# Will this change to a Trainium2 kernel pass its check?

The kernel runs 4 model parts in a row (falcon, t5enc, olmo, t5dec) on the 8 cores of one Trainium2 chip. It is written with Tile and Bass and kept as a source tree under src/, which a build step joins into one file. The check builds it, runs it in the instruction-level simulator with the race detector on, and compares the outputs with a reference. The source before the change passes.

## The change

~~~diff
--- a/src/common/exchange.py
+++ b/src/common/exchange.py
@@ -121,9 +121,10 @@
     def _settled(self, group, count, sources):
         if count:
             self.cc.wait_inc(group.slot, count, acquire_for_writing=sources, block_collective=True)
-    def settle_all(self):
+    def settle_all(self, but=()):
         for name in self.groups:
-            self.settle(name)
+            if name not in but:
+                self.settle(name)
     def forget(self, name, inst):
         for trigger in self.sent[name]:
             every = mybir.DependencyQuery.ANY_SYNC
--- a/src/common/handover.py
+++ b/src/common/handover.py
@@ -9,8 +9,8 @@
     ex.broadcast(name, x, src, BY_SENDER, group)
 def tokens_to_all(ex, name, x, src, group=None):
     ex.broadcast(name, x, src, SPREAD, group)
-def own_tokens(ex, name, own, src):
-    ex.exchange(name, own, src, TOKENS)
+def own_tokens(ex, name, own, src, group=None):
+    ex.exchange(name, own, src, TOKENS, group)
 def own_columns(engine, out, x, pid):
     engine.tensor_copy(out, x[:, bass.ds(pid * CW, CW)])
 def on_rank0(tc, engine, emit):
--- a/src/olmo/stages.py
+++ b/src/olmo/stages.py
@@ -22,10 +22,10 @@
     first_loads(s)
     make_constants(s)
     s.const.make("identf", "causal", "onesf")
-def load_ahead(s, keys_values):
+def load_ahead(s, keys):
     s.stream.load([half_load(s, 4), half_load(s, 5)], gate=[s.prog.next_x.behind])
-    keys_values()
-    s.wo_load = wo_load(s)
+    keys()
+    s.stream.load([wo_load(s)])
     ffn_tiles(s)
 def start(s):
     s.x, s.xown = s.prog.next_x.rows, s.prog.next_x.own
@@ -76,6 +76,7 @@
     rotate(s, k[1], "k", 1, s.kr[1])
     project(s, v[0], "w_v", 0, range(0, 4))
     send_statistics(s)
+    s.ex.settle_all(but=["sends"])
     project(s, v[0], "w_v", 0, range(4, KD))
     s.nc.scalar.copy(s.v[0][:], v[0][:])
 def send_mix(s, i, mt):
@@ -85,7 +86,7 @@
     act, dve = s.nc.scalar.copy, s.nc.vector.tensor_copy
     fill("squares")
     qk_scales(s)
-    load_ffn(s, [s.wo_load, *s.gu_loads[:2]], s.ssq_all[:])
+    load_ffn(s, s.gu_loads[:2], s.ssq_all[:])
     kh = [scale_keys(s, i, s.kr[i]) for i in range(NT)]
     qh = [scale_queries(s, i, s.qr[i]) for i in range(NT)]
     open_scores(s, 0)
@@ -120,22 +121,24 @@
     probs_T(s, 1)
     mt = mix_heads(s, 1)
     send_mix(s, 1, mt)
-    s.ex.settle("rows")
     make_late_constants(s)
-def output_projection(s, fill):
+def output_projection(s, fill, values, stores):
     s.ys = []
     x_part(s, 0)
     fill("mixed")
     for i in range(NT):
         s.ys.append(o_project(s, i))
-        s.ex.broadcast(f"y{i}", s.y_all[i][:], s.ys[i][:], BY_SENDER, group="sends")
-    s.ex.arrive("y0")
-    load_ffn(s, s.gu_loads[2:], s.y_all[0][:])
+        s.ex.exchange(f"y{i}", s.y_all[i][:], s.ys[i][:], BY_SENDER, group="sends")
+    load_ffn(s, s.gu_loads[2:6], s.y_all[0][:])
+    values()
+    s.stream.load(s.gu_loads[6:8])
+    stores()
+    s.stream.load(s.gu_loads[8:])
     for one in s.down_loads:
         s.stream.load([one])
     s.plan.leave(0)
     fill("rows")
-def hidden(s, share):
+def hidden(s):
     act, dve = s.nc.scalar.copy, s.nc.vector.tensor_copy
     y_norm(s, 0)
     for q, evac in enumerate((act, act, dve, dve)):
@@ -144,11 +147,9 @@
     gate_up_open(s, early)
     gate_up(s, early, range(0, 2), slice(0, P))
     x_part(s, 1)
-    s.ex.arrive("y1", hold=True)
     y_norm(s, 1)
     for q, evac in enumerate((act, act, dve, dve)):
         y_part(s, 1, q, evac)
-    share()
     gate_up(s, early, range(0, 2), slice(P, T))
     gate_up_open(s, late)
     gate_up(s, late, range(0, 2))
--- a/src/schedule.py
+++ b/src/schedule.py
@@ -13,13 +13,12 @@
     ("t5enc", t5enc.hidden, ("olmo", olmo.load_half), ("t5dec", t5dec.load_source)),
     ("olmo", olmo.early),
     ("t5enc", t5enc.rows),
-    ("olmo", olmo.load_ahead, ("t5dec", t5dec.load_keys_values)),
-    ("t5enc", t5enc.last_stores),
+    ("olmo", olmo.load_ahead, ("t5dec", t5dec.load_keys)),
     ("olmo", olmo.queries_keys_values),
     ("olmo", olmo.attention, ("t5dec", t5dec.fill)),
-    ("olmo", olmo.output_projection, ("t5dec", t5dec.fill)),
+    ("olmo", olmo.output_projection, ("t5dec", t5dec.fill), ("t5dec", t5dec.load_values), ("t5enc", t5enc.last_stores)),
     ("t5dec", t5dec.early),
-    ("olmo", olmo.hidden, ("t5dec", t5dec.share)),
+    ("olmo", olmo.hidden),
     ("t5dec", t5dec.early_rest),
     ("olmo", olmo.down_and_rows, ("t5dec", t5dec.fill)),
     ("t5dec", t5dec.load_behind_x),
--- a/src/t5dec/config.py
+++ b/src/t5dec/config.py
@@ -20,15 +20,15 @@
 UNITS_OLMO = dict(
     squares="T0.5.7 T1.4.6 T2.5.7 T3.4.6",
     mixed="K0.6",
-    rows="K1.4 V0.5 V1.4",
-    last="A0 K2.3 V2.0",
+    rows="K1.4 K2.5 K3.4",
+    last="A0 V0.3 V1.0",
 )
-UNITS_A = "K3"
-UNITS_B = "V3 X0 K4 G0 K5"
-UNITS_C = ("V4", "K6 K7 V5")
+UNITS_A = "V2"
+UNITS_B = "V3 X0 G0 *4"
+UNITS_C = ("K4", "K5 K6 K7 V4 V5")
 UNITS_X = ("v6 w6", "v7 w7", "", "")
 WARM_K, WARM_V = 1, 2
 WARM_MIX2, WARM_U2 = 13, 7
 DESC_BUSY, DESC_FREE = 1024, 8192
-DOWN_FIRST, DOWN_REST = (4,), (0, 1, 2, 3, 5, 6, 7)
+DOWN_AHEAD, DOWN_BEHIND = (0, 1, 2), (3, 4, 5, 6, 7)
 
--- a/src/t5dec/plan.py
+++ b/src/t5dec/plan.py
@@ -1,13 +1,13 @@
 from src.common.arena import Plan
 from src.common.config import CW, D, KB, KD, P
 from src.common.stream import by_rows, one_row
-from src.t5dec.config import DOWN_FIRST, DOWN_REST, FL, RT
+from src.t5dec.config import DOWN_AHEAD, FL, RT
 SBUF = {
     **{f"{name}{n}": 76 + 4 * n for n in range(4) for name in ("mem", "memT")},
     **{f"memT{n}": 4 * n - 16 for n in range(4, RT)},
     "wck": 56, "wcv": 64, "kT": 72, "v": 176,
     "wv": 152, "wq": 160, "wk": 168, "wo": 195, "wcq": 180, "g_a_row": 16, "g_c_row": 203, "g_m_row": 203.5,
-    "x_squares": 52, "mix1_all": 136, "u1_all": 140, "u2_all": 144, "mix2_all": 188, "outg": 132, "hid_all": 56,
+    "x_squares": 52, "mix1_all": 136, "u1_all": 140, "u2_all": 144, "mix2_all": 188, "outg": 176, "hid_all": 56,
     "wco": 92, "wg0": 100, "wu0": 105, "wg1": 110, "wu1": 115,
     "wg2": 160, "wu2": 165, "wg3": 170, "wu3": 152,
     **{f"wd{n}": at for n, at in enumerate((20, 22.5, 25, 27.5, 120, 157, 0, 2.5))},
@@ -34,9 +34,9 @@
 def first_loads(st):
     return row(st, "g_a", D) + row(st, "g_c", CW) + row(st, "g_m", CW)
 def next_loads(st):
-    return square(st, "wco") + ffn(st, 0) + ffn(st, 1) + w_down(st, DOWN_FIRST)
+    return square(st, "wo") + square(st, "wcq") + square(st, "wco") + ffn(st, 0)
 def last_loads(st):
-    return ffn(st, 2) + ffn(st, 3) + w_down(st, DOWN_REST)
+    return ffn(st, 1) + ffn(st, 2) + ffn(st, 3) + w_down(st, DOWN_AHEAD)
 def ffn(st, n):
     slots = lambda src: by_rows(st.ins[src])[:, 4 * n : 4 * n + 4, :]
     return [st.filled(f"{name}{n}", [P, 4, FL], slots(src)) for name, src in (("wg", "w_gate"), ("wu", "w_up"))]
--- a/src/t5dec/project.py
+++ b/src/t5dec/project.py
@@ -37,6 +37,6 @@
     for m in range(2):
         ps = st.bank("x2n", [P, P], n=m)
         st.nc.tensor.transpose(ps[:], xT[:, m, :], st.const.identf[:])
-        st.nc.vector.tensor_copy(out=cols[:, m, :], in_=ps[:])
+        st.copied = st.nc.vector.tensor_copy(out=cols[:, m, :], in_=ps[:])
     return xn
 
--- a/src/t5dec/stages.py
+++ b/src/t5dec/stages.py
@@ -5,13 +5,13 @@
 from src.common.pe import accumulate, project_T
 from src.common.program import Layer
 from src.t5dec.config import (
-    DESC_BUSY, DESC_FREE, HALF, KF, RT, S, T, UNITS_A, UNITS_B, UNITS_C, UNITS_OLMO, WARM_K, WARM_MIX2, WARM_U2, WARM_V,
-    half,
+    DESC_BUSY, DESC_FREE, DOWN_BEHIND, HALF, KF, RT, S, T, UNITS_A, UNITS_B, UNITS_C, UNITS_OLMO, WARM_K, WARM_MIX2, WARM_U2,
+    WARM_V, half,
 )
 from src.t5dec.cross import cross_attention
 from src.t5dec.ffn import down_matmuls, ffn_banks, ffn_hidden, ffn_matmuls
 from src.t5dec.memory import OWN_TILES, share_tiles, units
-from src.t5dec.plan import UNIT_BANKS, first_loads, last_loads, mem, next_loads, plan, square
+from src.t5dec.plan import UNIT_BANKS, first_loads, last_loads, mem, next_loads, plan, square, w_down
 from src.t5dec.project import gained_residual, project_residual, residual_by_token, square_row
 from src.t5dec.selfatt import (
     act_copy, broadcast_tokens, dve_scaled, self_mix, self_probT, self_qk, self_scores, self_softmax, self_v,
@@ -27,28 +27,27 @@
         project_T(self.nc, out, weight, x, then=self.ex.forget_all, **how)
 def load_source(st, n):
     st.stream.load(mem(st, n), desc=DESC_BUSY)
-def load_keys_values(st):
+def load_keys(st):
     st.tile("kT", [P, 2, S])
     st.tile("v", [P, RT, CW])
-    st.stream.load(mem(st, OWN_TILES - 1) + square(st, "wck") + square(st, "wcv"), desc=DESC_BUSY)
+    st.stream.load(mem(st, OWN_TILES - 1) + square(st, "wck"))
+def load_values(st):
+    st.stream.load(square(st, "wcv"))
 def fill(st, place):
     units(st, UNITS_OLMO[place])
-def share(st):
-    share_tiles(st, range(OWN_TILES))
 def early(st):
     st.stream.load(first_loads(st) + square(st, "wv"), desc=DESC_FREE)
 def early_rest(st):
     st.stream.load(square(st, "wq") + square(st, "wk"), desc=DESC_FREE)
-    st.stream.load(square(st, "wo") + square(st, "wcq"), desc=DESC_BUSY)
 def load_behind_x(st):
     st.stream.load(next_loads(st), gate=st.prog.next_x.rows, desc=DESC_BUSY)
-def open_block(st):
+def landing_zones(st):
     names = ("mix1_all", "u1_all", "u2_all")
     st.mix1_all, st.u1_all, st.u2_all = (st.tile(name, [P, KD, T]) for name in names)
     st.mix2_all = st.tile("mix2_all", [P, 2, KD, HALF])
     st.rows1, st.rows2 = (st.tile(name, [N_CORES, T], F32) for name in ("rows1", "rows2"))
     st.arriving = [st.mix1_all, st.u1_all, st.rows1, st.mix2_all, st.u2_all, st.rows2]
-    st.ex.open(16, st.arriving)
+    st.ex.land(*st.arriving)
 def flat(t):
     return t[:].rearrange("p k t -> p (k t)")
 def part(t, n):
@@ -69,10 +68,11 @@
     pT, rq = self_v(st, lambda: self_probT(st, prob, sums))
     st.keep_warm(WARM_V, 0)
     mix1 = self_mix(st, pT, rq)
-    open_block(st)
-    st.ex.exchange("mix1", flat(st.mix1_all), flat(mix1), SPREAD, group="mix1")
+    landing_zones(st)
+    st.ex.exchange("self", flat(st.mix1_all), flat(mix1), SPREAD, group="sends")
+    share_tiles(st, range(OWN_TILES))
     units(st, UNITS_B)
-    st.ex.settle("mix1")
+    st.ex.settle("sends")
     def send_u1(m, u):
         if m == 1:
             st.ex.exchange("u1", flat(st.u1_all), flat(u), SPREAD)
@@ -84,6 +84,7 @@
     st.ex.exchange("q1", st.rows1[:], square_row(st, "o", sq1)[:], ROWS)
     st.x1g = gained_residual(st, "x1g", st.x1, g_m)
     units(st, UNITS_C[1])
+    st.ex.settle("shared")
 def cross(st):
     st.stream.load(last_loads(st), gate=[st.u1_all[:]], desc=DESC_FREE)
     cross_attention(st, st.u1_all, st.rows1, lambda a, mix2: st.ex.exchange(
@@ -95,6 +96,7 @@
     x2, sq2 = project_residual(st, "co", "wco", parts, st.x1, st.x1g, st.t["g_m"], send_u2)
     st.ex.exchange("q2", st.rows2[:], square_row(st, "co", sq2)[:], ROWS)
     st.x2n = residual_by_token(st, x2)
+    st.stream.load(w_down(st, DOWN_BEHIND), after=st.copied, desc=DESC_BUSY)
     st.keep_warm(WARM_U2, 3)
 def feed_forward(st):
     st.hid_all = st.tile("hid_all", [P, KF, T])
--- a/src/t5enc/config.py
+++ b/src/t5enc/config.py
@@ -10,7 +10,7 @@
 N_SN, N_PB, N_PT = 2, 4, 8
 N_XY = 3
 N_HID = 4
-N_OUT = 4
+N_SEND = 3
 SSQ_GROUPS = ((0,), (1,), (2, 3), (4, 5))
 N_NEXT = 2
 def input_shard_spec():
--- a/src/t5enc/ffn.py
+++ b/src/t5enc/ffn.py
@@ -4,7 +4,7 @@
 from src.common.handover import columns_to_all, own_tokens, store_rows, to_rank0
 from src.common.norms import times_rows
 from src.common.pe import accumulate, project_T, turns
-from src.t5enc.config import NF, NT, N_NEXT, N_OUT
+from src.t5enc.config import NF, NT, N_NEXT, N_SEND
 from src.t5enc.oproj import ffn_columns, ssq_group
 def gate_up(e, i, j, bank):
     weight = lambda k, half: (e.w_g, e.w_u)[half][k // 8][:, k % 8, block(j)]
@@ -15,7 +15,7 @@
 def gelu(e, g, gu):
     return e.nc.scalar.activation(out=g[:], in_=gu[:, 0:P], func=ACTF.Gelu_apprx_tanh)
 def multiplied(e, i, j, g, gu):
-    return e.nc.vector.tensor_tensor(e.hid[i % 3][:, block(j)], g[:], gu[:, P : 2 * P], ALU.mult)
+    return e.nc.vector.tensor_tensor(e.hid[i % N_SEND][:, block(j)], g[:], gu[:, P : 2 * P], ALU.mult)
 def ffn_up(e, i, j):
     bank = e.next_bank()
     gate_up(e, i, j, bank)
@@ -31,7 +31,7 @@
         ("pe", NF): [*e.w_g, *e.w_u, e.xy[i]],
         ("dve", NF): [*banks, e.rb2[i % 2]],
         ("act", NF): [],
-        ("mul", NF): [*e.gu, *e.gl, e.hid[i % 3]],
+        ("mul", NF): [*e.gu, *e.gl, e.hid[i % N_SEND]],
     }
     if i + 1 < NT:
         done["mul", 3] = [e.ssq[ssq_group(i + 1)], e.sst[(i + 1) % 2]]
@@ -49,7 +49,7 @@
 def send_hid(e, i):
     land = e.hid_all[i] = e.tile(f"hid_all{i}", [P, 8, NF * P])
     e.ex.land(land)
-    e.ex.broadcast(f"hid{i}", land[:], e.hid[i % 3][:], BY_SENDER)
+    e.ex.broadcast(f"hid{i}", land[:], e.hid[i % N_SEND][:], BY_SENDER, group=f"hidden{i % N_SEND}")
     e.nc.gpsimd.nop()
     e.ex.forget(f"hid{i}", e.ex.arrive(f"hid{i}"))
 def down(e, i, lo, hi):
@@ -60,15 +60,15 @@
     forget = lambda inst: e.ex.forget(f"hid{i}", inst)
     accumulate(nc, bank[:, lo:hi], pairs, start=False, then=forget, skip_group_check=True)
     copy = nc.vector.tensor_copy if i == NT - 1 and hi == CW else nc.scalar.copy
-    copy(e.outp[i % N_OUT][:, lo:hi], bank[:, lo:hi])
+    copy(e.outp[i][:, lo:hi], bank[:, lo:hi])
 def send_out(e, i, lo, hi):
-    src = e.outp[i % N_OUT][:, lo:hi]
+    src = e.outp[i][:, lo:hi]
     if lo == 0:
         e.rows[i] = e.tile(f"rows{i}", [P, 8, CW])
         e.ex.land(e.rows[i])
     if i < N_NEXT:
-        columns_to_all(e.ex, f"rows{i}", e.rows[i][:], src)
-        own_tokens(e.ex, f"own{i}", e.own[:, i, :], src)
+        columns_to_all(e.ex, f"rows{i}", e.rows[i][:], src, group="rows")
+        own_tokens(e.ex, f"own{i}", e.own[:, i, :], src, group="rows")
     else:
         piece = (src, lambda rank: e.rows[i][:, rank, lo:hi])
         to_rank0(e.ex, {f"rows{i}": range(8)}, [piece], wait=hi == CW, group="rows")
--- a/src/t5enc/plan.py
+++ b/src/t5enc/plan.py
@@ -3,7 +3,7 @@
 from src.common.config import BF16, CW, D, F32, KB, KD, P, block
 from src.common.stream import Load, by_blocks, by_rows
 from src.t5enc.config import (
-    DH, FC, HEADS, NB, NF, NT, N_HID, N_NEXT, N_OUT, N_PB, N_PT, N_SN, N_XY, SSQ_GROUPS, STRIP, T,
+    DH, FC, HEADS, NB, NF, NT, N_HID, N_NEXT, N_PB, N_PT, N_SEND, N_SN, N_XY, SSQ_GROUPS, STRIP, T,
 )
 SBUF = dict(
     w_g=0,
@@ -35,7 +35,7 @@
     for names, size in (
         (("gu0", "gu1", "gu2"), 4 * P), (("gl0", "gl1", "gl2"), 2 * P), (("rb2_0", "rb2_1"), 4 * P),
         (("hid0", "hid1", "hid2"), 10 * P), (("sst0", "sst1"), 512),
-        ([f"outp{n}" for n in range(N_OUT)], 2 * CW),
+        ([f"outp{n}" for n in range(NT)], 2 * CW),
     ):
         for name in names:
             fixed[name], at = at, at + size
@@ -95,5 +95,5 @@
     e.pb, e.pt = e.tiles("pb", N_PB, [P, T]), e.tiles("pt", N_PT, [P, T])
 def ffn_tiles(e):
     e.gu, e.gl, e.rb2 = e.tiles("gu", 3, [P, 2 * P]), e.tiles("gl", 3, [P, P]), e.tiles("rb2_", 2, [P, P], F32)
-    e.hid, e.outp, e.sst = e.tiles("hid", 3, [P, NF * P]), e.tiles("outp", N_OUT, [P, CW]), e.tiles("sst", 2, [P, 256])
+    e.hid, e.outp, e.sst = e.tiles("hid", N_SEND, [P, NF * P]), e.tiles("outp", NT, [P, CW]), e.tiles("sst", 2, [P, 256])
 
--- a/src/t5enc/stages.py
+++ b/src/t5enc/stages.py
@@ -6,7 +6,7 @@
 from src.common.planner import dve_us
 from src.common.program import Layer
 from src.t5enc.attention import attend, normalize, scores, softmax, transpose_mix, transpose_p
-from src.t5enc.config import DH, NF, NT, N_NEXT, T
+from src.t5enc.config import DH, NF, NT, N_NEXT, N_SEND, T
 from src.t5enc.ffn import down, ffn_unit, ffn_up, send_hid, send_out, store_out
 from src.t5enc.oproj import ffn_columns, ffn_row, ffn_row_on_pool, ffn_stats, project_o, residual_t, send_xy
 from src.t5enc.plan import (
@@ -45,7 +45,7 @@
         own_columns(e.nc.gpsimd, e.xs[:, i, :], e.x[i], e.prog.pid(e.nc.gpsimd))
 def attention(e):
     attention_tiles(e)
-    e.ex.open(49, [*e.mix, *e.xy, *e.ssq, e.own])
+    e.ex.open(67, [*e.mix, *e.xy, *e.ssq, e.own])
     attention_banks(e)
     e.ring = e.banks(RINGS["attention"])
     e.s = [e.bank("s", [P, 1024], n=n) for n in range(2)]
@@ -156,6 +156,8 @@
     def unit(i):
         if i == 1:
             ffn_row(e, i)
+        if i >= N_SEND:
+            e.ex.settle(f"hidden{i % N_SEND}")
         ffn_unit(e, i)
         if i + 1 < NT:
             ffn_stats(e, i + 1)
~~~

## Review

The diff alters settle_all in src/common/exchange.py and drops the settling of "rows" in src/olmo/stages.py. The question: which semaphore does a group own, and what do open and broadcast do?

~~~text
$ cat -n src/common/exchange.py | sed -n '1,80p'
1	from contextlib import ExitStack
2	import concourse.bass as bass
3	from concourse import mybir
4	from src.common.config import CHIP, ENG, N_CORES
5	from src.common.routes import ARMS, address, mask_of, rank_of
6	BY_SENDER = dict(repeat="R p f -> S p R f")
7	ROWS = dict(repeat="R p f -> S (R p) f")
8	SPREAD = dict(repeat="R (i j) f -> S (R i) (j f)", sizes={"i": 16, "j": 8})
9	TOKENS = dict(rearrange="R (S t) c -> S (t R) c")
10	TOKENS_STACKED = dict(rearrange="R (S t) c -> S (R t) c")
11	TOKENS_BY_SENDER = dict(rearrange="R (S t) c -> S t R c")
12	OWN_SENDS = "own sends"
13	class Group:
14	    def __init__(self, slot):
15	        self.slot, self.due, self.sources = slot, dict.fromkeys(range(N_CORES), 0), {r: [] for r in range(N_CORES)}
16	class Exchange:
17	    def __init__(self, tc):
18	        self.tc, self.cc = tc, None
19	    def open(self, slots, landing, alternate=False):
20	        self.close()
21	        self.landing, self.block = [t[:] for t in landing], ExitStack()
22	        self.cc = self.block.enter_context(
23	            self.tc.collective(
24	                replica_groups=CHIP, sems=slots, shared_outs=self.landing, alternate_barrier_sems=alternate
25	            )
26	        )
27	        self.slots, self.owed, self.groups, self.sent = {}, {}, {}, {}
28	    def close(self):
29	        if self.cc is not None:
30	            self.settle_all()
31	            assert len(self.slots) == len(self.cc.sems) and not self.owed, (len(self.slots), list(self.owed))
32	            self.block.close()
33	            self.cc = None
34	    def land(self, *tiles):
35	        self.landing.extend(t[:] for t in tiles)
36	    def slot(self, name):
37	        if name not in self.slots:
38	            assert len(self.slots) < len(self.cc.sems), f"{name}: the block has {len(self.slots)} semaphores"
39	            self.slots[name] = self.cc.sems[len(self.slots)]
40	        return self.slots[name]
41	    def _group(self, name):
42	        if name not in self.groups:
43	            self.groups[name] = Group(self.slot(("settled", name)))
44	        return self.groups[name]
45	    def _owe(self, name, rank, count, aps):
46	        counts, zones = self.owed.setdefault(name, (dict.fromkeys(range(N_CORES), 0), []))
47	        counts[rank] += count
48	        zones.extend(ap for ap in aps if not any(ap is one for one in zones))
49	    def broadcast(self, name, dst, src, pattern, group=None):
50	        one = group and self._group(group)
51	        count = self.cc.remote_dma_broadcast_einops(
52	            dst, src, remote_sem=self.slot(name), local_sem=one.slot if one else None, **pattern
53	        )
54	        trigger = self.cc.last_trigger.ins
55	        self.sent.setdefault(name, []).append(trigger)
56	        self.tc.add_to_no_dep_group(OWN_SENDS, trigger)
57	        for rank in range(N_CORES):
58	            self._owe(name, rank, count, [dst])
59	            if one:
60	                one.due[rank] += self.tc.nc.gpsimd.remote_dma_broadcast_local_sem_inc
61	                one.sources[rank].append(src)
62	    def send(self, plan, group=None, then=None, engines=(ENG.Pool,), forget=False):
63	        one, seen = group and self._group(group), set()
64	        steps = {rank: plan(rank) for rank in range(N_CORES)}
65	        for rank, sends in steps.items():
66	            for name, moves in sends:
67	                self.slot(name)
68	                for lanes, _, dsts in moves:
69	                    for to, dst in dsts:
70	                        self._owe(name, to, len(lanes), [dst])
71	        for arm in self.tc.SwitchCoreId(list(engines), n=ARMS):
72	            rank = rank_of(arm)
73	            for name, moves in steps[rank]:
74	                transfers, taken = [], 0
75	                for lanes, src, dsts in moves:
76	                    mask = mask_of(lanes)
77	                    assert not mask & taken, (name, rank, lanes)
78	                    taken |= mask
79	                    to = []
80	                    for core, dst in dsts:
~~~

Lines 28 to 43 show that close settles every group and asserts that the count of used slots equals the opened count; a group takes one slot of its own. Settle itself was beyond line 80. The question: what do settle, settle_all, arrive and exchange reset or wait for, given the diff's new use of settle_all(but)?

~~~text
$ cat -n src/common/exchange.py | sed -n '80,159p'
80	                    for core, dst in dsts:
81	                        rid, pnc = address(arm, core, mask)
82	                        to.append(bass.Dst(dst, rid=rid, pnc=pnc, write_sem=self.slot(name).sem))
83	                    transfers.append(bass.RemoteDMATransfer(dma_engine_mask=mask, srcs=[src], dsts=to))
84	                    if one and rank not in seen:
85	                        one.sources[rank].append(src)
86	                sent = self.cc.remote_dma_fused(transfers, local_sem=one.slot if one else None)
87	                if forget:
88	                    self.tc.declare_no_dep(sent.ins, group=OWN_SENDS, reason="no bytes in common with them")
89	                if one and rank not in seen:
90	                    one.due[rank] += taken.bit_count()
91	            seen.add(rank)
92	            if then:
93	                then(rank)
94	    def arrive(self, name, aps=None, hold=False):
95	        counts, zones = self.owed.pop(name)
96	        assert len(set(counts.values())) == 1, (name, counts)
97	        return self.cc.wait_inc(
98	            self.slot(name), counts[0], acquire=zones if aps is None else aps, block_collective=hold
99	        )
100	    def arrive_at(self, rank, name, aps):
101	        return self.cc.wait_inc(self.slot(name), self.owed[name][0][rank], acquire=aps)
102	    def forget_owed(self, names):
103	        for name in names:
104	            self.owed.pop(name, None)
105	    def exchange(self, name, dst, src, pattern, group=None):
106	        self.broadcast(name, dst, src, pattern, group)
107	        return self.arrive(name)
108	    def settle(self, name):
109	        group = self.groups[name]
110	        due, group.due = group.due, dict.fromkeys(range(N_CORES), 0)
111	        sources, group.sources = group.sources, {r: [] for r in range(N_CORES)}
112	        if len(set(due.values())) == 1:
113	            every = []
114	            for ap in (ap for r in range(N_CORES) for ap in sources[r]):
115	                if not any(ap is one for one in every):
116	                    every.append(ap)
117	            self._settled(group, due[0], every)
118	        elif any(due.values()):
119	            for arm in self.tc.SwitchCoreId([ENG.Pool], n=ARMS):
120	                self._settled(group, due[rank_of(arm)], sources[rank_of(arm)])
121	    def _settled(self, group, count, sources):
122	        if count:
123	            self.cc.wait_inc(group.slot, count, acquire_for_writing=sources, block_collective=True)
124	    def settle_all(self):
125	        for name in self.groups:
126	            self.settle(name)
127	    def forget(self, name, inst):
128	        for trigger in self.sent[name]:
129	            every = mybir.DependencyQuery.ANY_SYNC
130	            self.tc.declare_no_dep(inst.ins, trigger, query=every, reason="the arrivals cover this core's own block")
131	        return inst
132	    def forget_all(self, inst):
133	        self.tc.declare_no_dep(inst.ins, group=OWN_SENDS, reason="the arrivals cover this core's own block")
134	        return inst
~~~

Settle, lines 108 to 123, takes the sum due, zeroes it and then waits for it; sources are acquired for writing there, and exchange, lines 105 to 107, arrives at once. The hunks of src/olmo/stages.py drop a settle of "rows" and change the order of loads. The question: which sources, groups and stages stand around these hunks?

~~~text
$ cat -n src/olmo/stages.py | sed -n '14,93p'
14	from src.olmo.spreads import gain_rows, make_constants, make_late_constants, spread_angles, spread_gains
15	class Decoder(Layer):
16	    def __init__(self, prog):
17	        super().__init__(prog, "olmo", plan())
18	        self.w = {}
19	def load_half(s, n):
20	    s.stream.load([half_load(s, n)])
21	def early(s):
22	    first_loads(s)
23	    make_constants(s)
24	    s.const.make("identf", "causal", "onesf")
25	def load_ahead(s, keys_values):
26	    s.stream.load([half_load(s, 4), half_load(s, 5)], gate=[s.prog.next_x.behind])
27	    keys_values()
28	    s.wo_load = wo_load(s)
29	    ffn_tiles(s)
30	def start(s):
31	    s.x, s.xown = s.prog.next_x.rows, s.prog.next_x.own
32	    s.nc.scalar.preload_act_table_set("natural_log_exp_and_others")
33	    s.xT = s.tile("xT", [P, KD, T])
34	    s.stat, s.rsc = s.tile("stat", [P, 4], F32), s.tile("rsc", [P, 4], F32)
35	    s.qT, s.kT = s.tile("qT", [P, H, T]), s.tile("kT", [P, H, T])
36	    s.v = [s.tile(f"v{i}", [P, CW]) for i in range(NT)]
37	    s.sm = [s.tile(f"sm{i}", [P, 8], F32) for i in range(NT)]
38	    s.sc, s.pr, s.pn, s.pts, s.x2ps, s.yn, s.gu, s.fs, s.gu_fresh = {}, {}, {}, {}, {}, {}, {}, {}, set()
39	    s.qr = [s.tile(f"qr{i}", [P, CW], F32) for i in range(NT)]
40	    s.kr = [s.tile(f"kr{i}", [P, CW], F32) for i in range(NT)]
41	def landing_zones(s):
42	    s.ssq_all = s.tile("ssq_all", [4 * N_CORES, P], F32)
43	    s.mix_all = [s.tile(f"mix_all{i}", [P, N_CORES, H, P]) for i in range(NT)]
44	    s.y_all = [s.tile(f"y_all{i}", [P, N_CORES, YW], F32) for i in range(NT)]
45	    s.y_own = [s.tile(f"y_own{i}", [P, YW], F32) for i in range(NT)]
46	    part = lambda i, n: s.tile(f"part_all{i}_{n}", [P, 512], key=f"part_all{i}", plus=n * KB)
47	    s.part_all = [[part(i, n) for n in range(4)] for i in range(NT)]
48	    s.ex.land(s.ssq_all, *s.mix_all, *s.y_all, *s.y_own, *s.part_all[0], *s.part_all[1])
49	def queries_keys_values(s):
50	    start(s)
51	    transpose_x(s, 0)
52	    q = [s.bank("q", [P, CW], n=0)]
53	    project(s, q[0], "w_q", 0, range(0, 8))
54	    spread_angles(s)
55	    spread_gains(s)
56	    gain_rows(s)
57	    transpose_x(s, 1)
58	    v = s.vps = [s.bank("v", [P, CW], n=i) for i in range(NT)]
59	    project(s, q[0], "w_q", 0, range(8, KD))
60	    sum_squares(s, q[0], 0, 0)
61	    for i in range(NT):
62	        rope_tables(s, i, "q", s.gq)
63	        rope_tables(s, i, "k", s.gk)
64	    landing_zones(s)
65	    rotate(s, q[0], "q", 0, s.qr[0])
66	    q.append(s.bank("q", [P, CW], n=1))
67	    project(s, q[1], "w_q", 1)
68	    sum_squares(s, q[1], 1, 0)
69	    rotate(s, q[1], "q", 1, s.qr[1])
70	    k = [s.bank("k", [P, CW], n=i) for i in range(NT)]
71	    project(s, k[0], "w_k", 0)
72	    sum_squares(s, k[0], 0, 1)
73	    rotate(s, k[0], "k", 0, s.kr[0])
74	    project(s, k[1], "w_k", 1)
75	    sum_squares(s, k[1], 1, 1)
76	    rotate(s, k[1], "k", 1, s.kr[1])
77	    project(s, v[0], "w_v", 0, range(0, 4))
78	    send_statistics(s)
79	    project(s, v[0], "w_v", 0, range(4, KD))
80	    s.nc.scalar.copy(s.v[0][:], v[0][:])
81	def send_mix(s, i, mt):
82	    flat = lambda t, dims: t[:].rearrange(f"p {dims}h t -> p {dims}(h t)")
83	    s.ex.exchange(f"heads{i}", flat(s.mix_all[i], "r "), flat(mt, ""), BY_SENDER, group="sends")
84	def attention(s, fill):
85	    act, dve = s.nc.scalar.copy, s.nc.vector.tensor_copy
86	    fill("squares")
87	    qk_scales(s)
88	    load_ffn(s, [s.wo_load, *s.gu_loads[:2]], s.ssq_all[:])
89	    kh = [scale_keys(s, i, s.kr[i]) for i in range(NT)]
90	    qh = [scale_queries(s, i, s.qr[i]) for i in range(NT)]
91	    open_scores(s, 0)
92	    project(s, s.vps[1], "w_v", 1, range(0, 5))
93	    for i in range(NT):
~~~

The exchange class shows settle as the guard of sent sources. The hunks at lines 120 and 144 of src/olmo/stages.py drop the settling of "rows", the hold on "y1" and move loads. The question: what order do attention, output_projection and hidden give to sends, loads and the units of the decoder?

~~~text
$ cat -n src/olmo/stages.py | sed -n '94,173p'
94	        heads_T(s, "keys", kh[i], s.kT, i, dve)
95	        heads_T(s, "queries", qh[i], s.qT, i, act)
96	    scores(s, 0)
97	    open_scores(s, 1)
98	    scores(s, 1)
99	    row_max(s, 0, 0)
100	    row_max(s, 0, 1)
101	    exponentials(s, 0, 0)
102	    exponentials(s, 0, 1)
103	    row_max(s, 1, 0)
104	    project(s, s.vps[1], "w_v", 1, range(5, 11))
105	    s.keep_warm(1, 1)
106	    normalize(s, 0, 0)
107	    normalize(s, 0, 1)
108	    exponentials(s, 1, 0)
109	    row_max(s, 1, 1)
110	    exponentials(s, 1, 1)
111	    probs_T(s, 0)
112	    mt = mix_heads(s, 0)
113	    send_mix(s, 0, mt)
114	    project(s, s.vps[1], "w_v", 1, range(11, KD))
115	    act(s.v[1][:], s.vps[1][:])
116	    s.x2T = s.tile("x2T", [P, KD, T])
117	    s.keep_warm(1, 0)
118	    normalize(s, 1, 0)
119	    normalize(s, 1, 1)
120	    probs_T(s, 1)
121	    mt = mix_heads(s, 1)
122	    send_mix(s, 1, mt)
123	    s.ex.settle("rows")
124	    make_late_constants(s)
125	def output_projection(s, fill):
126	    s.ys = []
127	    x_part(s, 0)
128	    fill("mixed")
129	    for i in range(NT):
130	        s.ys.append(o_project(s, i))
131	        s.ex.broadcast(f"y{i}", s.y_all[i][:], s.ys[i][:], BY_SENDER, group="sends")
132	    s.ex.arrive("y0")
133	    load_ffn(s, s.gu_loads[2:], s.y_all[0][:])
134	    for one in s.down_loads:
135	        s.stream.load([one])
136	    s.plan.leave(0)
137	    fill("rows")
138	def hidden(s, share):
139	    act, dve = s.nc.scalar.copy, s.nc.vector.tensor_copy
140	    y_norm(s, 0)
141	    for q, evac in enumerate((act, act, dve, dve)):
142	        y_part(s, 0, q, evac)
143	    early, late = range(0, 4), range(4, 8)
144	    gate_up_open(s, early)
145	    gate_up(s, early, range(0, 2), slice(0, P))
146	    x_part(s, 1)
147	    s.ex.arrive("y1", hold=True)
148	    y_norm(s, 1)
149	    for q, evac in enumerate((act, act, dve, dve)):
150	        y_part(s, 1, q, evac)
151	    share()
152	    gate_up(s, early, range(0, 2), slice(P, T))
153	    gate_up_open(s, late)
154	    gate_up(s, late, range(0, 2))
155	    gate_up(s, range(0, 8), range(2, 14))
156	    s.nc.scalar.preload_act_table_set("silu_and_others")
157	    finish_hidden(s, range(14, KD))
158	    for i in range(NT):
159	        s.ex.broadcast("own_y", s.y_own[i][:], s.ys[i][:], TOKENS, group="sends")
160	    s.ex.arrive("own_y")
161	def down_and_rows(s, fill):
162	    s.nc.scalar.preload_act_table_set("natural_log_exp_and_others")
163	    s.late = s.tile("late", [P, 4, CW], F32)
164	    part = lambda i, n: s.tile(f"part{i}_{n}", [P, 512], key="part", plus=(4 * i + n) * KB)
165	    s.part = [[part(i, n) for n in range(4)] for i in range(NT)]
166	    def send_part(i, n, name, cols=slice(0, 512)):
167	        s.ex.broadcast(name, s.part_all[i][n][:, cols], s.part[i][n][:, cols], TOKENS_STACKED, group="sends")
168	    s.own_ss = {}
169	    down_late_last(s, 0, (0, 1, 2))
170	    for n in range(4):
171	        if n == 3:
172	            down(s, 0, n)
173	        send_part(0, n, "part0")
~~~

Every group named for a send in those lines is "sends", and line 123 settled "rows" after both mix sends. The diff opens 67 slots instead of 49 and joins the decoder's block of 16 to it. The question: which names, groups and settles exist in src/t5dec?

~~~text
$ grep -rnE '(\.(exchange|broadcast|send|open|arrive|arrive_at|settle|settle_all|forget|forget_owed|land|close|slot)\(|group=|to_rank0\()' src/t5dec
src/t5dec/stages.py:51:    st.ex.open(16, st.arriving)
src/t5dec/stages.py:73:    st.ex.exchange("mix1", flat(st.mix1_all), flat(mix1), SPREAD, group="mix1")
src/t5dec/stages.py:75:    st.ex.settle("mix1")
src/t5dec/stages.py:78:            st.ex.exchange("u1", flat(st.u1_all), flat(u), SPREAD)
src/t5dec/stages.py:84:    st.ex.exchange("q1", st.rows1[:], square_row(st, "o", sq1)[:], ROWS)
src/t5dec/stages.py:89:    cross_attention(st, st.u1_all, st.rows1, lambda a, mix2: st.ex.exchange(
src/t5dec/stages.py:93:    send_u2 = lambda m, u: st.ex.exchange(f"u2{m}", part(st.u2_all, m), u[:, m, :], SPREAD)
src/t5dec/stages.py:96:    st.ex.exchange("q2", st.rows2[:], square_row(st, "co", sq2)[:], ROWS)
src/t5dec/stages.py:103:    st.ex.land(st.hid_all, st.outg)
src/t5dec/stages.py:117:        st.ex.exchange(f"h{n}", part(st.hid_all, n), hid[:], SPREAD)
src/t5dec/stages.py:127:    rows_to_rank0(st, res)
src/t5dec/stages.py:128:def rows_to_rank0(st, res):
src/t5dec/stages.py:136:    to_rank0(st.ex, sets, [piece(h) for h in range(2)], stores=stores)
src/t5dec/memory.py:15:    st.ex.land(*(st.tile(f"memT{n}", [P, KD, P]) for n in range(OWN_TILES, RT)))
src/t5dec/memory.py:17:    st.ex.send(to_sibling(moves), "shared", forget=True)
src/t5dec/memory.py:19:        st.ex.arrive(f"mem{n}")
~~~

The question: which names and groups does src/ outside the decoder use, so that the count of 67 slots and any shared semaphore can be judged?

~~~text
$ grep -rnE '(ex\.(exchange|broadcast|send|open|arrive|arrive_at|settle|settle_all|forget|forget_owed|close|slot)\(|group=[^n]|to_rank0\(|_to_all\()' src
src/common/handover.py:8:def columns_to_all(ex, name, x, src, group=None):
src/common/handover.py:9:    ex.broadcast(name, x, src, BY_SENDER, group)
src/common/handover.py:10:def tokens_to_all(ex, name, x, src, group=None):
src/common/handover.py:11:    ex.broadcast(name, x, src, SPREAD, group)
src/common/handover.py:13:    ex.exchange(name, own, src, TOKENS)
src/common/handover.py:25:def to_rank0(ex, sets, pieces, *, own=True, lanes=reach, wait=True, group=None, stores=None):
src/common/handover.py:36:                ex.arrive_at(0, name, [dst(r) for r in ranks for _, dst in pieces])
src/common/handover.py:39:    ex.send(plan, group, then, (ENG.Pool, ENG.SP) if stores else (ENG.Pool,))
src/common/handover.py:41:        ex.forget_owed(sets)
src/common/routes.py:24:def lanes_to_rank0(small):
src/common/exchange.py:49:    def broadcast(self, name, dst, src, pattern, group=None):
src/common/exchange.py:62:    def send(self, plan, group=None, then=None, engines=(ENG.Pool,), forget=False):
src/common/exchange.py:88:                    self.tc.declare_no_dep(sent.ins, group=OWN_SENDS, reason="no bytes in common with them")
src/common/exchange.py:105:    def exchange(self, name, dst, src, pattern, group=None):
src/common/exchange.py:133:        self.tc.declare_no_dep(inst.ins, group=OWN_SENDS, reason="the arrivals cover this core's own block")
src/common/pe.py:35:def column_to_all(nc, ps, terms, ident, **how):
src/common/pe.py:37:def row_to_all(nc, ps, row, ones):
src/common/planner.py:126:            self.ex.send(plan, group)
src/common/planner.py:127:            self.ex.arrive(name, zones)
src/common/planner.py:131:        return self.op(name, {"pool": (0.1, self.scoped(name, lambda: self.ex.settle(group)))}, [a], prio)
src/t5dec/stages.py:51:    st.ex.open(16, st.arriving)
src/t5dec/stages.py:73:    st.ex.exchange("mix1", flat(st.mix1_all), flat(mix1), SPREAD, group="mix1")
src/t5dec/stages.py:75:    st.ex.settle("mix1")
src/t5dec/stages.py:78:            st.ex.exchange("u1", flat(st.u1_all), flat(u), SPREAD)
src/t5dec/stages.py:84:    st.ex.exchange("q1", st.rows1[:], square_row(st, "o", sq1)[:], ROWS)
src/t5dec/stages.py:89:    cross_attention(st, st.u1_all, st.rows1, lambda a, mix2: st.ex.exchange(
src/t5dec/stages.py:93:    send_u2 = lambda m, u: st.ex.exchange(f"u2{m}", part(st.u2_all, m), u[:, m, :], SPREAD)
src/t5dec/stages.py:96:    st.ex.exchange("q2", st.rows2[:], square_row(st, "co", sq2)[:], ROWS)
src/t5dec/stages.py:117:        st.ex.exchange(f"h{n}", part(st.hid_all, n), hid[:], SPREAD)
src/t5dec/stages.py:127:    rows_to_rank0(st, res)
src/t5dec/stages.py:128:def rows_to_rank0(st, res):
src/t5dec/stages.py:136:    to_rank0(st.ex, sets, [piece(h) for h in range(2)], stores=stores)
src/t5dec/memory.py:17:    st.ex.send(to_sibling(moves), "shared", forget=True)
src/t5dec/memory.py:19:        st.ex.arrive(f"mem{n}")
src/t5dec/selfatt.py:12:    column_to_all(st.nc, ps[:], [rs[:]], st.const.identf[0:n, 0:n])
src/olmo/stages.py:83:    s.ex.exchange(f"heads{i}", flat(s.mix_all[i], "r "), flat(mt, ""), BY_SENDER, group="sends")
src/olmo/stages.py:123:    s.ex.settle("rows")
src/olmo/stages.py:131:        s.ex.broadcast(f"y{i}", s.y_all[i][:], s.ys[i][:], BY_SENDER, group="sends")
src/olmo/stages.py:132:    s.ex.arrive("y0")
src/olmo/stages.py:147:    s.ex.arrive("y1", hold=True)
(84 lines in all)
~~~

The printed part of the list shows group "mix1" at src/t5dec/stages.py:73 and 75, which the diff drops, and that memory.py:17 sends into a group "shared"; sends outside it were cut off. The hunk at line 156 of src/t5enc/stages.py adds a settle. The question: when are hid, rows and outp sent and stored?

~~~text
$ cat -n src/t5enc/stages.py | sed -n '143,222p'
143	            ffn_stats(e, 0)
144	        activate, gate = ffn_up(e, i, j)
145	        if j == 0:
146	            ffn_row(e, 0)
147	        later.pop()()
148	        activate()
149	        later.append(gate)
150	        if j == 2:
151	            ffn_columns(e, 1)
152	            ffn_stats(e, 1)
153	        if j == NF - 1:
154	            later.pop()()
155	            send_hid(e, i)
156	    def unit(i):
157	        if i == 1:
158	            ffn_row(e, i)
159	        ffn_unit(e, i)
160	        if i + 1 < NT:
161	            ffn_stats(e, i + 1)
162	        if i == 2:
163	            e.ex.arrive(f"xy{NT - 1}", hold=True)
164	        send_hid(e, i)
165	        if i + 1 < NT:
166	            ffn_row_on_pool(e, i + 1)
167	    def dn(i):
168	        for cols in [(0, CW)] if i < NT - 1 else [(0, P), (P, CW)]:
169	            down(e, i, *cols)
170	            send_out(e, i, *cols)
171	    return {"F": up, "G": unit, "D": dn, "W": lambda i: store_out(e, i)}
~~~

The diff gives the encoder six outp tiles in place of four through the table in src/t5enc/plan.py, where the hunk at line 35 lays out fixed places. The question: at which bytes do the outp tiles now lie?

~~~text
$ cat -n src/t5enc/plan.py | sed -n '8,72p'
8	SBUF = dict(
9	    w_g=0,
10	    strips=20,
11	    w_u=56,
12	    w_o=76, qt=84, kt=87,
13	    w_k=92, w_q=100, w_v=108,
14	    xt=116,
15	    w_d=164,
16	)
17	MIX = 92 * KB
18	HID = (116 * KB, 126 * KB, 92 * KB, 102 * KB)
19	XYRAW = 136 * KB
20	SN = X_AT["olmo"]
21	PB = SN + N_SN * T * 4
22	PT = PB + N_PB * T * 2
23	BANKS = dict(pt=(0, 1), o=2, s=(4, 6))
24	RINGS = dict(start=(4, 5, 2, 3, 0, 1, 6, 7), attention=(3,), hand_over=(4, 5, 6, 7, 3), ffn=range(8))
25	def plan():
26	    fixed = {name: at * KB for name, at in SBUF.items()}
27	    for i in range(6):
28	        fixed |= {f"xy{i}": X_AT["t5enc"] + 4 * KB * i, f"mix{i}": MIX + 4 * KB * i, f"rows{i}": SN + 4 * KB * i}
29	        fixed[f"hid_all{i}"] = HID[i % N_HID]
30	    fixed |= {f"sn{n}": SN + T * 4 * n for n in range(N_SN)}
31	    fixed |= {f"pb{n}": PB + T * 2 * n for n in range(N_PB)}
32	    fixed |= {f"pt{n}": PT + T * 2 * n for n in range(N_PT)}
33	    fixed |= {"junk": PT, "xyraw": XYRAW}
34	    at = 20 * KB
35	    for names, size in (
36	        (("gu0", "gu1", "gu2"), 4 * P), (("gl0", "gl1", "gl2"), 2 * P), (("rb2_0", "rb2_1"), 4 * P),
37	        (("hid0", "hid1", "hid2"), 10 * P), (("sst0", "sst1"), 512),
38	        ([f"outp{n}" for n in range(N_OUT)], 2 * CW),
39	    ):
40	        for name in names:
41	            fixed[name], at = at, at + size
42	    fixed |= {"g_a": 204 * KB, "own": X_AT["olmo own"]}
43	    rest = [(204 * KB + 32, 204 * KB + 896), (184 * KB, 189 * KB), (90 * KB, 92 * KB)]
44	    return Plan(fixed, [(189 * KB, 204 * KB), *rest], BANKS)
45	def plan_first_loads(e, host, after):
46	    halves = e.filled_parts("w_k", 2, [P, 8, CW], lambda n: by_rows(e.ins["w_k"])[:, block(n, 8), :], "w_k")
47	    g_a = e.filled("g_a", [P, KD], e.ins["g_a"][:].rearrange("(p j) -> p j", p=P))
48	    w_q, w_v = (e.filled(name, [P, KD, CW], by_rows(e.ins[name])) for name in ("w_q", "w_v"))
49	    e.w_k, e.g_a, e.w_q, e.w_v = [one.tile for one in halves], g_a.tile, w_q.tile, w_v.tile
50	    order = dict(w_k0=(0.5, halves[0]), w_k1=(0.5, halves[1]), g_a=(0.01, g_a), w_q=(1.0, w_q), w_v=(1.0, w_v))
51	    return {
52	        name: host.load(f"t5enc.{name}", mbytes, [one], [after], prio=55) for name, (mbytes, one) in order.items()
53	    }
54	def weight(e, which, k, cols):
55	    return e.w_k[k // 8][:, k % 8, cols] if which == "w_k" else {"w_q": e.w_q, "w_v": e.w_v}[which][:, k, cols]
56	def rest_loads(e):
57	    ins = e.ins
58	    strip = lambda h: bass.AP(ins["pos_bias"], h * NB, [[1, P], [1, STRIP]])
59	    loads = e.filled_parts("strip", HEADS, [P, STRIP], strip, "strips")
60	    e.bias = [one.tile for one in loads]
61	    e.g_m = e.tile("g_m", [P, 2])
62	    with e.nc.allow_non_contiguous_dma(reason="256 gains, 2 per partition"):
63	        e.stream.load([*loads, Load(e.g_m, ins["g_m"][:].rearrange("(m p) -> p m", p=P))])
64	    rows = ins["w_o"][:, :].rearrange("(r p j) n -> p r j n", p=P, j=2)
65	    loads = [e.filled("w_o", [P, KD, CW], rows, lambda t: t[:].rearrange("p (r j) n -> p r j n", j=2))]
66	    halves = lambda key, k, n, name: e.filled_parts(
67	        key, 2, [P, k, n], lambda half: by_blocks(ins[name][block(half, k * P), :]), key
68	    )
69	    w_g, w_u, w_d = halves("w_g", 8, FC, "w_gate"), halves("w_u", 8, FC, "w_up"), halves("w_d", 4 * NF, CW, "w_down")
70	    e.stream.load([*loads, w_g[0], w_u[0], w_g[1], w_u[1], *w_d])
71	    e.w_o = loads[0].tile
72	    e.w_g, e.w_u, e.w_d = ([one.tile for one in w] for w in (w_g, w_u, w_d))
~~~

The diff adds outp tiles at the end of the encoder's fixed places and lets last_stores run during the olmo layer's output projection. The question: at which bytes does src/olmo/plan.py place the tiles that are written before that, and which of them can meet the encoder's outp and rows tiles?

~~~text
$ cat -n src/olmo/plan.py | sed -n '1,75p'
1	from src.common.arena import X_AT, Plan
2	from src.common.config import CW, D, KB, KD, P, block
3	from src.common.stream import Load, by_blocks, one_row
4	from src.olmo.config import E, F, LOAD_DEPTH
5	SBUF = dict(
6	    xT=0,
7	    w_q0=32, w_q1=36, w_k0=40, w_k1=44, w_v0=48, w_v1=52, comb=112, ang4=113,
8	    prob0=32, prob1=33, qh0=35, kh0=35.5, qh1=36, kh1=36.5, wo=168,
9	    x2T=32, hT=40, part=44, yn0=44, yn1=48,
10	    wg0=92, wu0=96, wg1=100, wu1=104, wg2=108, wu2=112, wg3=116, wu3=120, wg4=124,
11	    wu4=148, wg5=152, wu5=156, wg6=160, wu6=168,
12	    wd0=92, wd1=100, wd2=108, wd3=116,
13	    mix_all1=132, part_all0=136,
14	    late=140,
15	)
16	LANDING = dict(y_all0=4160, y_all1=4160, y_own0=544, y_own1=544, ssq_all=512, part_all1=4 * KB)
17	BANKS = dict(
18	    xt=(4, 5, 6, 7), q=(0, 2), k=(1, 3), v=(4, 5), ang=3, gb=(1, 2), gm=7, st=6,
19	    tot=6, keys=(0, 4), queries=(1, 7), sc=((2, 3), (6, 0)), pt=((4, 1), (4, 5)), mx=((2, 3), (6, 7)),
20	    x2=((0, 1, 2, 3), (6, 7, 4, 5)), y=((4, 5), (6, 7)), gu=range(8),
21	    dn=(((0,), (1,), (2,), (3,)), ((5,), (6,), (7, 2), (5, 3))),
22	    oss=(6, 0), ft=(7, 2), fo=(4, 1),
23	)
24	def plan():
25	    fixed, at = {name: int(at * KB) for name, at in SBUF.items()}, 180 * KB
26	    fixed["mix_all0"] = X_AT["t5dec"]
27	    for name, size in LANDING.items():
28	        fixed[name], at = at, at + size
29	    return Plan(fixed, [(8 * KB, 20 * KB), (at, 204 * KB + 896), (20 * KB, 31 * KB)], BANKS)
30	def half_load(s, n):
31	    m, h = ("w_q", "w_k", "w_v")[n // 2], n % 2
32	    one = s.filled(f"{m}{h}", [P, 8, CW], s.ins[m].rearrange("(h p k) n -> h p k n", p=P, k=8)[h])
33	    s.w |= {(m, 8 * h + k): one.tile[:, k, :] for k in range(8)}
34	    return one
35	def first_loads(s):
36	    ins = s.ins
37	    s.grow, s.gm8, s.ang4 = s.tile("grow", [1, 3, CW]), s.tile("gm8", [8, CW]), s.tile("ang4", [64, 2, 4, 64])
38	    loads = [Load(s.grow, one_row(ins[m]), s.grow[:, j, :]) for j, m in enumerate(("g_qn", "g_kn", "g_a2"))]
39	    loads.append(Load(s.gm8, ins["g_m2"].rearrange("(b c) -> b c", b=8)))
40	    angles = lambda m: ins[m].rearrange("(a b) e -> a b e", b=4)
41	    loads += [Load(s.ang4, angles(m), s.ang4[:, j, :, :]) for j, m in enumerate(("cos", "sin"))]
42	    s.stream.load(loads)
43	def wo_load(s):
44	    one = s.filled("wo", [P, KD, CW], s.ins["w_o"].rearrange("(h e) n -> e h n", e=E))
45	    s.wo = one.tile
46	    return one
47	def ffn_tiles(s):
48	    s.wgu, s.wgu_tile, s.gu_loads = {}, {}, []
49	    views = [s.ins[m].rearrange("(r p i) n -> p r i n", p=P, i=2) for m in ("w_gate", "w_up")]
50	    cuts = (0, 1, 2, 3, 4, 5, 6, 8)
51	    for lo, hi in zip(cuts, cuts[1:]):
52	        for j in range(2):
53	            s.gu_loads.append(s.filled(f"w{'gu'[j]}{lo}", [P, hi - lo, 2, F], views[j][:, lo:hi, :, :]))
54	            t = s.gu_loads[-1].tile
55	            for r in range(lo, hi):
56	                s.wgu[j, r], s.wgu_tile[j, r] = t[:, r - lo, :, :], t
57	    src = by_blocks(s.ins["w_down"])
58	    s.down_loads = s.filled_parts("wd", 4, [P, 2, D], lambda q: src[:, block(q, 2), :])
59	    s.wd = [one.tile for one in s.down_loads]
60	def load_ffn(s, loads, gate):
61	    s.stream.load(loads, depth=LOAD_DEPTH, gate=[gate])
~~~

outp starts at 20480 + 1536 + 768 + 1024 + 3840 + 1024 = 28672 and six of 512 bytes end at 31744, the end of the olmo range (20 KB, 31 KB) in line 29. Lines 156 to 171 showed store_out but not last_stores. The question: how does X_AT place rows, and how does the arena place a new tile?

~~~text
$ cat -n src/common/arena.py | sed -n '1,80p'
1	from concourse import mybir
2	from src.common.config import BF16, F32, KB, P
3	SBUF_BYTES = 212_480
4	BANK, BANKS = 2048, 8
5	CONST_AT = 209_792
6	X_AT = {"t5enc": 32 * KB, "olmo": 140 * KB, "olmo own": 31 * KB, "t5dec": 128 * KB}
7	def size_of(shape, dtype):
8	    size = mybir.dt.size(dtype)
9	    for n in shape[1:]:
10	        size *= n
11	    return -(-size // 32) * 32
12	class Plan:
13	    def __init__(self, fixed, small, banks=()):
14	        self.fixed, self.free, self.placed = fixed, [list(stretch) for stretch in small], {}
15	        self.banks = dict(banks)
16	        self.asked = set()
17	    def check(self):
18	        entries = {*self.fixed, *(("bank", name) for name in self.banks)}
19	        assert self.asked >= entries, entries - self.asked
20	    def leave(self, n):
21	        self.free[n][0] = self.free[n][1]
22	    def place(self, key, size):
23	        self.asked.add(key)
24	        if key in self.fixed:
25	            return self.fixed[key]
26	        if key not in self.placed:
27	            stretch = next((s for s in self.free if s[0] + size <= s[1]), None)
28	            assert stretch, f"no {size} bytes left for {key}: {self.free}"
29	            self.placed[key] = stretch[0]
30	            stretch[0] += size
31	        return self.placed[key]
32	class Banks:
33	    def __init__(self, arena, order):
34	        self.arena, self.order, self.turn = arena, list(order), 0
35	    def next(self, shape, dtype=F32, name="turn"):
36	        index = self.order[self.turn % len(self.order)]
37	        self.turn += 1
38	        return self.arena.bank(f"{name}_b{index}", index, shape, dtype)
39	class Arena:
40	    def __init__(self, sbuf, psum):
41	        self.sbuf, self.psum = sbuf, psum
42	    def tile(self, plan, name, shape, dtype=BF16, key=None, plus=0, bufs=1):
43	        size = size_of(shape, dtype)
44	        at = plan.place(key or name, size * bufs) + plus
45	        assert shape[0] <= P and at + size * bufs <= SBUF_BYTES, (name, at, size)
46	        return self.sbuf.tile(list(shape), dtype, name=name, offset=at, bufs=bufs)
47	    def bank(self, name, index, shape, dtype=F32):
48	        assert index * BANK + size_of(shape, dtype) <= BANKS * BANK, (name, index)
49	        return self.psum.tile(list(shape), dtype, name=name, offset=BANK * index)
~~~

The same two plans leave the life of the sources open. The question: where do next_x, last_stores, store_out, send_xy and rows stand in the encoder?

~~~text
$ grep -rnE '(def (last_stores|rows|store_out|send_xy|hand_over|send_statistics|store_rows)|last_stores|\.behind|settle\(|settle_all|arrive\(|W[0-9]|ex\.send|\.exchange\(|group=|group\))' src/t5enc
src/t5enc/stages.py:61:def rows(e):
src/t5enc/stages.py:64:    e.prog.next_x.behind = e.hid_all[NT - 1][:]
src/t5enc/stages.py:65:def last_stores(e):
src/t5enc/stages.py:102:    F0.1 X2 F0.2 F0.3 X3 O4 O5 E0 E1 E2 X4 F0.4 L0 X5 G1 L1 G2 L2 D0 G3 L3 D1 W0 G4 W1 G5
src/t5enc/stages.py:105:LAST_STORES = "W2 W3 W4 W5"
src/t5enc/stages.py:120:            e.ex.arrive(f"mix{i}")
src/t5enc/stages.py:131:        "H": lambda i: e.ex.arrive(f"mix{i}", hold=True),
src/t5enc/stages.py:163:            e.ex.arrive(f"xy{NT - 1}", hold=True)
src/t5enc/plan.py:76:    e.ssq = [t(f"ssq_in{n}", [8 * 32 * len(group)]) for n, group in enumerate(SSQ_GROUPS)]
src/t5enc/plan.py:86:    e.ssqrow = [t(f"ssqrow{n}", [32 * len(group)]) for n, group in enumerate(SSQ_GROUPS)]
src/t5enc/ffn.py:54:    e.ex.forget(f"hid{i}", e.ex.arrive(f"hid{i}"))
src/t5enc/ffn.py:74:        to_rank0(e.ex, {f"rows{i}": range(8)}, [piece], wait=hi == CW, group="rows")
src/t5enc/ffn.py:75:def store_out(e, i):
src/t5enc/ffn.py:77:        e.ex.arrive(f"rows{i}", hold=True)
src/t5enc/qkv.py:23:def rows_of(e, col, out_rows):
src/t5enc/oproj.py:26:def send_xy(e, i):
src/t5enc/oproj.py:30:        e.ex.arrive(f"xy{i}")
src/t5enc/oproj.py:40:        e.ex.arrive(f"ssq{n}", [e.ssq[n][:]])
src/t5enc/oproj.py:42:    return next(n for n, group in enumerate(SSQ_GROUPS) if i in group)
~~~

The decoder now joins the encoder's block and shares its memory tiles after mix1 rather than in olmo.hidden; self_attention settles "shared" at its end. The question: in src/t5dec/stages.py, what stands between the landing zones and the earlier tiles at the same places?

~~~text
$ cat -n src/t5dec/stages.py | sed -n '55,126p'
55	    return flat(t)[:, 1024 * n : 1024 * n + 1024]
56	def self_attention(st, last_rows):
57	    [st.x] = st.prog.next_x.rows
58	    own_columns(st.nc.gpsimd, st.tile("xs", [P, CW])[:], st.x, st.prog.pid(st.nc.gpsimd))
59	    ssq = x_squares(st)
60	    x_transposed(st)
61	    units(st, UNITS_A)
62	    self_qk(st, "qsT", "wq", act_copy(st))
63	    x_scales(st, ssq)
64	    self_qk(st, "ksT", "wk", dve_scaled(st))
65	    st.keep_warm(WARM_K, 0)
66	    scores = self_scores(st)
67	    prob, sums = self_softmax(st, scores)
68	    last_rows()
69	    pT, rq = self_v(st, lambda: self_probT(st, prob, sums))
70	    st.keep_warm(WARM_V, 0)
71	    mix1 = self_mix(st, pT, rq)
72	    open_block(st)
73	    st.ex.exchange("mix1", flat(st.mix1_all), flat(mix1), SPREAD, group="mix1")
74	    units(st, UNITS_B)
75	    st.ex.settle("mix1")
76	    def send_u1(m, u):
77	        if m == 1:
78	            st.ex.exchange("u1", flat(st.u1_all), flat(u), SPREAD)
79	    x0, g_c, g_m = st.t["xsT"], st.t["g_c"], st.t["g_m"]
80	    x0g = gained_residual(st, "x0g", x0, g_c)
81	    parts = [(slice(0, T), lambda k: st.mix1_all[:, k, :])]
82	    st.x1, sq1 = project_residual(st, "o", "wo", parts, x0, x0g, g_c, send_u1)
83	    units(st, UNITS_C[0])
84	    st.ex.exchange("q1", st.rows1[:], square_row(st, "o", sq1)[:], ROWS)
85	    st.x1g = gained_residual(st, "x1g", st.x1, g_m)
86	    units(st, UNITS_C[1])
87	def cross(st):
88	    st.stream.load(last_loads(st), gate=[st.u1_all[:]], desc=DESC_FREE)
89	    cross_attention(st, st.u1_all, st.rows1, lambda a, mix2: st.ex.exchange(
90	        f"mix2{a}", st.mix2_all[:, a].rearrange("p k t -> p (k t)"), flat(mix2), SPREAD
91	    ))
92	    st.keep_warm(WARM_MIX2, 3)
93	    send_u2 = lambda m, u: st.ex.exchange(f"u2{m}", part(st.u2_all, m), u[:, m, :], SPREAD)
94	    parts = [(half(a), lambda k, a=a: st.mix2_all[:, a, k, :]) for a in range(2)]
95	    x2, sq2 = project_residual(st, "co", "wco", parts, st.x1, st.x1g, st.t["g_m"], send_u2)
96	    st.ex.exchange("q2", st.rows2[:], square_row(st, "co", sq2)[:], ROWS)
97	    st.x2n = residual_by_token(st, x2)
98	    st.keep_warm(WARM_U2, 3)
99	def feed_forward(st):
100	    st.hid_all = st.tile("hid_all", [P, KF, T])
101	    st.outg = st.tile("outg", [P, N_CORES, CW])
102	    st.arriving.append(st.hid_all)
103	    st.ex.land(st.hid_all, st.outg)
104	    ffn_banks(st)
105	    even, odd = list(range(0, KD, 2)), list(range(1, KD, 2))
106	    ffn_matmuls(st, 0, st.u2_all, even)
107	    ffn_matmuls(st, 1, st.u2_all, even)
108	    rs3 = token_inv_rms(st, "rs3", st.rows2)
109	    ffn_matmuls(st, 0, st.u2_all, odd)
110	    rsb = broadcast_tokens(st, "rsb3", rs3)
111	    for n in range(5):
112	        if n == 1:
113	            ffn_matmuls(st, n, st.u2_all, odd)
114	        elif n > 1:
115	            ffn_matmuls(st, n, st.u2_all, even + odd)
116	        hid = ffn_hidden(st, n, rsb)
117	        st.ex.exchange(f"h{n}", part(st.hid_all, n), hid[:], SPREAD)
118	    dps = [st.bank("down", [P, P], n=h) for h in range(2)]
119	    for n in range(5):
120	        down_matmuls(st, n, dps, st.hid_all)
121	    seen = [st.t[f"{name}{n}"] for name, parts in (("wg", 4), ("wu", 4), ("wd", 8)) for n in range(parts)]
122	    see(st.nc.sync, [t[:] for t in [*seen, *st.arriving, st.t["wco"]]])
123	    res = st.tile("res", [P, CW])
124	    for h in range(2):
125	        cols = slice(P * h, P * h + P)
126	        st.nc.vector.tensor_tensor(out=res[:, cols], in0=dps[h][:], in1=st.x2n[:, cols], op=ALU.add)
~~~

The last lines showed mix1, landing zones and units in the decoder's order. They did not show what closes the block, nor the tracking of landing zones in lib/. The stage lists of the encoder were seen in part. The question for the check: does the single block of 67 slots, with the later stores and shares, run clean against the reference?

## Verdict

1. The change joins the decoder's block to the one that the encoder opens, gives encoder sends local groups, settles "rows" earlier, and moves loads, last_stores and the memory share.
2. Slots: 49 + 16 - 1 ("mix1" group joins "sends") + 3 (hidden0 to hidden2) = 67. Name "mix1" becomes "self", away from the encoder's mix names. The names of the last sends were not read, so a collision is likely absent, not excluded.
3. hid reuse: unit(i) from i = 3 settles hidden{i % 3} before it writes, and exchange.py:108-123 acquires the sources. Each group is settled before its next send.
4. outp: 28672 + 6 * 512 = 31744, the end of olmo's range (20 KB, 31 KB). settle_all stands after send_statistics, earlier than line 123 did. Tiles there are placed in rising order; the writers at 30 to 31 KB were not read, so this stays open, likely harmless.
5. Late last_stores: rows2 to rows5 lie at 148 to 164 KB, under wu4, wg5, wu5, wg6. Those four are among gu_loads[8:], issued after stores(). gu_loads[2:8] lie at 100 to 124 KB.
6. Without the barrier of open, mix1_all at 136 KB lies over part_all0. A sender likely needs the x of each core first, and that follows the reads. memT4 to memT7 land later than before. This is the heaviest risk, open in lib/, and it likely holds.
7. outg at 176 KB shares v's start.
The kernel likely passes.

Forecast: passes.

## The check

~~~text
tile_stack_falcon_t5_olmo_t5dec.py: 50 modules, 3261 lines
Relative error of output 0 in the simulator: 4.741e-03
Relative error of output 1 in the simulator: 6.352e-03
Relative error of output 2 in the simulator: 7.200e-03
Relative error of output 3 in the simulator: 8.164e-03
1 passed
~~~

## What the pass rests on

The changed kernel passed, so the count of 67 slots and the open points held, though the pass does not show why. The new groups hidden0 to hidden2 give each hid broadcast a local semaphore. The question: where does lib/concourse/tile.py speak of local_sem and of acquire_for_writing?

~~~text
$ grep -rnE 'local_sem|acquire_for_writing' lib/concourse/tile.py
(library or docs, not printed)
~~~

That grep names places of local_sem in lib/concourse/tile.py. The hunk at src/olmo/stages.py line 136 sets stores() before the loads gu_loads[8:], whose tiles meet rows2 to rows5. The question: what do rows and last_stores do in src/t5enc/stages.py, and which stages do the lists of units there give to D and W?

~~~text
$ cat -n src/t5enc/stages.py | sed -n '44,123p'
44	    for i in range(NT):
45	        own_columns(e.nc.gpsimd, e.xs[:, i, :], e.x[i], e.prog.pid(e.nc.gpsimd))
46	def attention(e):
47	    attention_tiles(e)
48	    e.ex.open(67, [*e.mix, *e.xy, *e.ssq, e.own])
49	    attention_banks(e)
50	    e.ring = e.banks(RINGS["attention"])
51	    e.s = [e.bank("s", [P, 1024], n=n) for n in range(2)]
52	    run(ATTENTION, attention_steps(e))
53	def hidden(e, halves, sources):
54	    attention_banks(e)
55	    ffn_tiles(e)
56	    e.steps = {**attention_steps(e), **feed_forward_steps(e), "L": halves, "E": sources}
57	    e.ring = e.banks(RINGS["hand_over"])
58	    run(HAND_OVER, e.steps)
59	    e.ring = e.banks(RINGS["ffn"])
60	    run(HIDDEN, e.steps)
61	def rows(e):
62	    run(ROWS, e.steps)
63	    e.prog.next_x = NextX([e.rows[i][:].rearrange("p r c -> p (r c)") for i in range(N_NEXT)], e.own)
64	    e.prog.next_x.behind = e.hid_all[NT - 1][:]
65	def last_stores(e):
66	    run(LAST_STORES, e.steps)
67	def attention_banks(e):
68	    e.pt_bank, e.o_bank = [e.bank("pt", [P, 512], n=n) for n in range(2)], e.bank("o", [P, 512])
69	def start_steps(e):
70	    evacs, first = [], []
71	    def project_k(i):
72	        if i == 0:
73	            first.extend(e.next_bank() for _ in range(2))
74	            first_k(e, first, 0, KD // 2)
75	        elif i == 1:
76	            first_k(e, first, KD // 2, KD)
77	            evacs.extend(lambda n=n, bank=bank: scale_qk(e, "w_k", n, bank) for n, bank in enumerate(first))
78	        else:
79	            evacs.append(project_qk(e, "w_k", i))
80	    return {
81	        "B": lambda n: keep_busy(e, n),
82	        "T": lambda i: transpose_x(e, i),
83	        "U": lambda i: row_stats(e, i),
84	        "R": lambda i: row_broadcast(e, e.split[:, 2 * i : 2 * i + 2], e.rb[:, block(i)]),
85	        "K": project_k,
86	        "E": lambda i: evacs.pop(0)(),
87	        "Q": lambda i: project_qk(e, "w_q", i)(),
88	        "V": lambda b: project_v(e, b)(),
89	    }
90	START = """
91	    T0 U0 T1 U1 B1 K0 T2 R0 K1 E0 R1 U2 E1 T3 K2 R2 E2 U3 T4 K3 R3 U4 E3 T5 K4 R4 K5 E4 U5
92	    R5 E5 Q0 V0
93	"""
94	ATTENTION = """
95	    S0 Q2 S1 Q1 P0 V5 S2 V1 P1 V4 S3 V3 P2 S4 V2 P3 S5 A0 Q3 A1 N0 P4 M0 A2 P5 S6 Q4 S7 A3 N1
96	    Q5 P6 M1 S8 A4 Y0 P7 A5 S9 N2 O0 P8 A6 X0 S10 H1 A7 M2 N3 P9 S11 O1
97	"""
98	HAND_OVER = """
99	    A8 M3 A9 N4 P10 Y3 P11 X1 M4 A10 A11 F0.0 N5 O2 O3 M5
100	"""
101	HIDDEN = """
102	    F0.1 X2 F0.2 F0.3 X3 O4 O5 E0 E1 E2 X4 F0.4 L0 X5 G1 L1 G2 L2 D0 G3 L3 D1 W0 G4 W1 G5
103	"""
104	ROWS = "D2 D3 D4 D5"
105	LAST_STORES = "W2 W3 W4 W5"
106	def attention_steps(e):
107	    def unit(u):
108	        scores(e, u)
109	        softmax(e, u)
110	    def transposes(u):
111	        transpose_p(e, u, 0)
112	        transpose_p(e, u, 1)
113	    def mix(i):
114	        transpose_mix(e, i)
115	        if i >= 2:
116	            e.mix.append(e.tile(f"mix{i}", [P, 8, 2 * P]))
117	            e.ex.land(e.mix[i])
118	        e.ex.broadcast(f"mix{i}", e.mix[i][:], e.mixt[i % 2][:], BY_SENDER)
119	        if i != 1:
120	            e.ex.arrive(f"mix{i}")
121	    def output(i):
122	        if i == 0:
123	            e.xyraw = e.tile("xyraw", [P, 2, T])
~~~

The stage lists showed that D2 to D5 make up ROWS and that W2 to W5 are the stores of last_stores. In lib/concourse/tile.py the grep pointed to lines 629 to 678, the class text on local_sem. The question: what holds back a writer of a send's source when a local_sem is named and its wait is left out?

~~~text
$ cat -n lib/concourse/tile.py | sed -n '622,700p'
(library or docs, not printed)
~~~

The grep also pointed to lines 733 to 801 of lib/concourse/tile.py, the text of wait_inc. The question: does the text of wait_inc show a refusal of a local_sem send whose source is written before any wait on its slot?

~~~text
$ cat -n lib/concourse/tile.py | sed -n '728,806p'
(library or docs, not printed)
~~~

The class text in lib/concourse/tile.py said that a send with a local_sem has no completion tracked by Tile, and that the kernel is to announce each send's increment by a wait_inc on the slot, in the arm that issued the send, with its sources in acquire_for_writing. wait_inc's text shows no refusal for leaving this out. The question: does the settle before unit(i), i >= 3, alone order the rewrite of hid after its broadcast?

The settle of hidden{i % 3} before ffn_unit(e, i) waits until the broadcast three units earlier has read its hid tile, and holds the vector engine's writes in multiplied. Since the change names a group in send_hid, Tile tracks no completion of that send. Without the settle, G5 rewrites hid2 while Tile tracks nothing about the completion of G2's send. For hid0 and hid1, D0 and D1 stand before G3 and G4 and may cover them.

~~~diff
--- a/src/t5enc/stages.py
+++ b/src/t5enc/stages.py
@@ -156,8 +156,6 @@
     def unit(i):
         if i == 1:
             ffn_row(e, i)
-        if i >= N_SEND:
-            e.ex.settle(f"hidden{i % N_SEND}")
         ffn_unit(e, i)
         if i + 1 < NT:
             ffn_stats(e, i + 1)
~~~

Likely a data race: the build should succeed, and the race detector should raise RaceCondition in the simulator, for the vector engine's write of a hid tile, likely hid2, against the DMA read of the earlier broadcast.

~~~text
tile_stack_falcon_t5_olmo_t5dec.py: 50 modules, 3259 lines
E   concourse.bass_interp.WorkerRaceCondition: Worker process crashed during simulation: 1 (exit code 1), 2 (exit code 1), 3 (exit code 1), 4 (exit code 1), 5 (exit code 1), 6 (exit code 1), 7 (exit code 1), 8 (exit code 1)
E   Worker 1 raised bass_rust.RaceCondition: Single-core race (core 0)
E   WRITE(hid0_15212) without proper synchronization with prior op READ(hid0_15212) that updates collective_14_88 to 80, but this WRITE only waited on collective_14_88 >= 64. The prior op reads the source of core 0's remote-DMA group 52: 3 of 8 directions arrived; core 0 semaphore 140: arrival value 58, this WRITE is ordered after 72; core 7 semaphore 140: arrival value 62, this WRITE is ordered after 56; core 3 semaphore 140: arrival value 62, this WRITE is ordered after 56 (semaphore values counted in increments since the start of the program).
E   Prior Instruction I-15728 :  PL RemoteDMABroadcastHostgenTriggerAnt wait:S[DVE_88]>=353 out=[dt.bfloat16@hid_all0_15727_set:[[5120, 128], [1, 5120]]] in=[dt.bfloat16@hid0_15212_set:[[640, 128], [1, 640]]] contiguous_bytes=1280 remote_sem=140 remote_sem_name=collective_15_88 local_sem_update=SyncUpdate(sync_type='semaphore', id=139, ant_name='collective_14_88', update_mode='sem-add-imm', update_value=16, update_reg=None) src_stride_d=0 src_stride_i=262144 src_stride_j=0 dst_stride_s=1280 dst_stride_i=262144 dst_stride_j=0 dim_i=128 dim_j=1 dst_shared=False cce=0 cce_dtype=0 replica_group_size=8 port_peer_only=False  layer=timed_kernel/t5enc_stages__hidden
E   Current Instruction I-16421 : DVE TensorTensor wait:S[relay_act]>=29 out=[dt.bfloat16@hid0_15212_set:[[640, 128], [1, 128]]] in=[dt.bfloat16@gl0_15207_set:[[128, 128], [1, 128]], dt.bfloat16@gu0_15204_set+128:[[256, 128], [1, 128]]] op=AluOpType.mult  update:S[relay_mul]++1 layer=timed_kernel/t5enc_stages__hidden
E   Prior READ AP: PhysicalAccessPattern(ap=[[640, 128], [1, 640]], offset=0, dtype=dt.bfloat16, dynamic_ap_info=None, memref='hid0_15212', memsetref='hid0_15212_set', shape_register=None, bass_ap=None)
E   Current WRITE AP: PhysicalAccessPattern(ap=[[640, 128], [1, 128]], offset=0, dtype=dt.bfloat16, dynamic_ap_info=None, memref='hid0_15212', memsetref='hid0_15212_set', shape_register=None, bass_ap=None)
E   Shadow view of prior READ:2211
E   Shadow view of current WRITE:764
E   Prior Instruction Traceback:
E     File "test_sim_stack_falcon_t5_olmo_t5dec.py", line 1161, in test_tile_stack_falcon_t5_olmo_t5dec
E       _rtest()
E     File "test_sim_stack_falcon_t5_olmo_t5dec.py", line 867, in test_tile_stack_falcon_t5_olmo_t5dec
E       _ret = tile_stack_falcon_t5_olmo_t5dec_kernel(tc, ins, outs)
E     File "src/main.py:10, in tile_stack_falcon_t5_olmo_t5dec_kernel
E       schedule__run_layers(tc, ins, outs)
E     File "src/schedule.py:34, in schedule__run_layers
E       stage(layers[name], *(schedule__partial(work, layers[guest]) for guest, work in guests))
E     File "src/t5enc/stages.py:60, in t5enc_stages__hidden
E       common_order__run(t5enc_stages__HIDDEN, e.steps)
E     File "src/common/order.py:27, in common_order__run
E       steps[word[0]](*map(int, word[1:].split(".")))
E     File "src/t5enc/stages.py:155, in up
E       t5enc_ffn__send_hid(e, i)
E     File "src/t5enc/ffn.py:52, in t5enc_ffn__send_hid
E       e.ex.broadcast(f"hid{i}", land[:], e.hid[i % t5enc_config__N_SEND][:], common_exchange__BY_SENDER, group=f"hidden{i % t5enc_config__N_SEND}")
E     File "src/common/exchange.py:51, in broadcast
E       count = self.cc.remote_dma_broadcast_einops(
E     File "concourse/tile.py", line 989, in remote_dma_broadcast_einops
E     File "concourse/bass.py", line 830, in remote_dma_broadcast_einops
E   Current Instruction Traceback:
E     File "test_sim_stack_falcon_t5_olmo_t5dec.py", line 1161, in test_tile_stack_falcon_t5_olmo_t5dec
E       _rtest()
E     File "test_sim_stack_falcon_t5_olmo_t5dec.py", line 867, in test_tile_stack_falcon_t5_olmo_t5dec
E       _ret = tile_stack_falcon_t5_olmo_t5dec_kernel(tc, ins, outs)
E     File "src/main.py:10, in tile_stack_falcon_t5_olmo_t5dec_kernel
E       schedule__run_layers(tc, ins, outs)
E     File "src/schedule.py:34, in schedule__run_layers
...
E     File "src/t5enc/ffn.py:18, in t5enc_ffn__multiplied
E       return e.nc.vector.tensor_tensor(e.hid[i % t5enc_config__N_SEND][:, common_config__block(j)], g[:], gu[:, common_config__P : 2 * common_config__P], common_config__ALU.mult)
E   caused by RuntimeError: in instruction I-16421: OpDebugInfo(OpDebugInfoData { op_name: None, tensorizer_id: None, filename: Some("tile_stack_falcon_t5_olmo_t5dec.py"), lineno: Some(2979), bass_funcname: Some("t5enc_ffn__multiplied"), kernel_name: Some("test_tile_stack_falcon_t5_olmo_t5dec:timed_kernel/t5enc_stages__hidden"), 
E   (The other workers' errors are in this exception's `raised`, and on stderr.)
1 failed
~~~

## Why

In src/t5enc/ffn.py the change names a group, hence a local_sem, in send_hid. The class text in lib/concourse/tile.py says that Tile then tracks nothing about that send's completion. In src/t5enc/stages.py, unit(i) from i = 3 settles hidden{i % 3}, which acquires the hid tile for writing. With that settle removed, worker 1 raised RaceCondition: the vector engine's write of hid0 was ordered after collective_14_88 >= 64, while the earlier broadcast's read updates it to 80. The runs do not isolate the 67 slots, the outp tiles, the later stores or the joined block.

In these runs, rewriting hid after its broadcast held with no group named and with a group plus its settle, and failed with the group kept and the settle removed.

Read before the verdict: src/common/exchange.py:1-80, src/common/exchange.py:80-159, src/olmo/stages.py:14-93, src/olmo/stages.py:94-173, src/t5enc/stages.py:143-222, src/t5enc/plan.py:8-72, src/olmo/plan.py:1-75, src/common/arena.py:1-80, src/t5dec/stages.py:55-126.
